# Will this change to a Trainium2 kernel pass its check?

The kernel runs 3 model parts in a row (unet, rnnt, qwen05) on the 8 cores of one Trainium2 chip. It is written with Tile and Bass and kept as a source tree under src/, which a build step joins into one file. The check builds it, runs it in the instruction-level simulator with the race detector on, and compares the outputs with a reference. The source before the change passes.

## The change

~~~diff
--- a/src/unet/attention.py
+++ b/src/unet/attention.py
@@ -1,20 +1,22 @@
 from src.common.matmul import accumulate
 from src.common.shapes import ACT, BF16, D, P
 from src.common.softmax import divided, exponents, turn
-from src.unet.config import HEADS, OWN, ROWS, RUNS, TILES
+from src.unet.config import OWN, ROWS, RUNS, TILES
 class Attention:
     def __init__(self, k, q, k_all, v_all, vec):
         self.k, self.q, self.k_all, self.v_all, self.vec = k, q, k_all, v_all, vec
         self.mix, self.p, self.tot, self.pt = k.sb("mix", [P, TILES, OWN], BF16), {}, {}, {}
-    def scores(self, h):
-        k, (j, half) = self.k, divmod(h, 2)
-        part = slice(half * D, half * D + D)
-        keys = self.k_all[part, :, j * OWN : (j + 1) * OWN].rearrange("p r (i s) -> p i r s", i=RUNS)
-        ps = k.ps("s_ps", [OWN, RUNS, 8, 16], h)
+    def scores(self, j):
+        k, keys = self.k, self.k_all[:, :, j * OWN : (j + 1) * OWN].rearrange("p r (i s) -> p i r s", i=RUNS)
+        ps = [k.ps("s_ps", [OWN, RUNS, 8, 16], half) for half in range(2)]
         for lo, hi in ((0, 4), (4, RUNS)):
-            k.nc.tensor.matmul(ps[:, lo:hi], lhsT=self.q[part, j, :], rhs=keys[:, lo:hi], start=True, stop=True)
-        self.p[h] = k.sb(f"p{h % 3}", [OWN, ROWS], BF16)
-        self.tot[h] = exponents(k, "u", ps[:].rearrange("q i r s -> q (i r s)"), self.p[h][:], h % 3)
+            for half in range(2):
+                part = slice(half * D, half * D + D)
+                k.nc.tensor.matmul(ps[half][:, lo:hi], lhsT=self.q[part, j, :], rhs=keys[part, lo:hi], start=True, stop=True)
+        for half in range(2):
+            h = 2 * j + half
+            self.p[h] = k.sb(f"p{h % 3}", [OWN, ROWS], BF16)
+            self.tot[h] = exponents(k, "u", ps[half][:].rearrange("q i r s -> q (i r s)"), self.p[h][:], h % 3)
     def turned(self, h):
         k = self.k
         k.nc.vector.reciprocal(out=self.tot[h][:], in_=self.tot[h][:])
@@ -35,12 +37,11 @@
             k.nc.tensor.transpose(ps[:], self.pair[:].rearrange("q a d -> q (a d)"), k.consts.ident[:OWN, :OWN])
             k.nc.scalar.activation(out=self.mix[:, j, :], in_=ps[:], func=ACT.Identity, bias=self.vec["b_v"][:, j : j + 1], scale=1.0)
     def run(self):
-        for step in range(HEADS + 2):
-            if step < HEADS:
-                self.scores(step)
-            if 1 <= step <= HEADS:
-                self.turned(step - 1)
-            if step >= 2:
-                self.mixed(step - 2)
+        for j in range(TILES + 1):
+            if j < TILES:
+                self.scores(j)
+            for h in (2 * j - 2, 2 * j - 1) if j else ():
+                self.turned(h)
+                self.mixed(h)
         return self.mix
 
~~~

## Review

The diff moves the score matmuls of two heads into one call of scores and runs turned and mixed for both heads afterwards. This look reads the file of the diff whole, before the change, to ask how p, tot, pt, pair and the PSUM tiles are named, written and read around the hunks.

~~~text
$ cat -n src/unet/attention.py | sed -n '1,60p'
1	from src.common.matmul import accumulate
2	from src.common.shapes import ACT, BF16, D, P
3	from src.common.softmax import divided, exponents, turn
4	from src.unet.config import HEADS, OWN, ROWS, RUNS, TILES
5	class Attention:
6	    def __init__(self, k, q, k_all, v_all, vec):
7	        self.k, self.q, self.k_all, self.v_all, self.vec = k, q, k_all, v_all, vec
8	        self.mix, self.p, self.tot, self.pt = k.sb("mix", [P, TILES, OWN], BF16), {}, {}, {}
9	    def scores(self, h):
10	        k, (j, half) = self.k, divmod(h, 2)
11	        part = slice(half * D, half * D + D)
12	        keys = self.k_all[part, :, j * OWN : (j + 1) * OWN].rearrange("p r (i s) -> p i r s", i=RUNS)
13	        ps = k.ps("s_ps", [OWN, RUNS, 8, 16], h)
14	        for lo, hi in ((0, 4), (4, RUNS)):
15	            k.nc.tensor.matmul(ps[:, lo:hi], lhsT=self.q[part, j, :], rhs=keys[:, lo:hi], start=True, stop=True)
16	        self.p[h] = k.sb(f"p{h % 3}", [OWN, ROWS], BF16)
17	        self.tot[h] = exponents(k, "u", ps[:].rearrange("q i r s -> q (i r s)"), self.p[h][:], h % 3)
18	    def turned(self, h):
19	        k = self.k
20	        k.nc.vector.reciprocal(out=self.tot[h][:], in_=self.tot[h][:])
21	        self.pt[h] = k.sb(f"pt{h % 2}", [P, RUNS, OWN], BF16)
22	        turn(k, self.p.pop(h), RUNS, k.ps("pt_ps", [P, RUNS, OWN], h, dtype=BF16), self.pt[h],
23	             k.nc.vector.tensor_copy if h % 2 else k.nc.scalar.copy)
24	    def mixed(self, h):
25	        k, (j, half) = self.k, divmod(h, 2)
26	        ps = k.ps("mix_ps", [OWN, D])
27	        first = accumulate(k.nc, ps[:], ((self.pt[h][:, i, :], self.v_all[:, i, h * D : h * D + D]) for i in range(RUNS)))
28	        if h == 0:
29	            k.stream.window("values", first)
30	        if half == 0:
31	            self.pair = k.sb(f"pair{j % 2}", [OWN, 2, D], BF16)
32	        divided(k, self.pair[:, half, :], ps[:], self.tot.pop(h)[:])
33	        if half:
34	            ps = k.ps("pair_ps", [P, OWN], dtype=BF16)
35	            k.nc.tensor.transpose(ps[:], self.pair[:].rearrange("q a d -> q (a d)"), k.consts.ident[:OWN, :OWN])
36	            k.nc.scalar.activation(out=self.mix[:, j, :], in_=ps[:], func=ACT.Identity, bias=self.vec["b_v"][:, j : j + 1], scale=1.0)
37	    def run(self):
38	        for step in range(HEADS + 2):
39	            if step < HEADS:
40	                self.scores(step)
41	            if 1 <= step <= HEADS:
42	                self.turned(step - 1)
43	            if step >= 2:
44	                self.mixed(step - 2)
45	        return self.mix
~~~

Lines 16, 17, 21 and 22 show p named by h modulo 3 and popped in turned; under the new order heads 2j-2 and 2j+1 share a name while the older is unturned. From the import at line 3, this look asks how exponents uses its index h modulo 3 and how divided and turn read their arguments.

~~~text
$ cat -n src/common/softmax.py | sed -n '1,40p'
1	from src.common.shapes import ACT, ALU, AX, F32
2	def exponents(k, name, scores, p, slot):
3	    nc, rows = k.nc, scores.shape[0]
4	    low, tot = (k.sb(f"{name}_{n}{slot}", [rows, 1], F32) for n in ("max", "sum"))
5	    nc.vector.tensor_reduce(out=low[:], in_=scores, axis=AX.X, op=ALU.max, negate=True)
6	    nc.scalar.activation(out=p, in_=scores, func=ACT.Exp, bias=low[:], scale=1.0, accum_out=tot[:])
7	    return tot
8	def turn(k, p, blocks, ps, out, copy):
9	    rows = p.shape[0]
10	    for b in range(blocks):
11	        k.nc.tensor.transpose(ps[:, b, :], p[:, b * 128 : b * 128 + 128], k.consts.ident[:rows, :rows])
12	    copy(out[:, :blocks, :], ps[:, :blocks, :])
13	def divided(k, out, mixed, tot):
14	    k.nc.vector.tensor_scalar(out=out, in0=mixed, scalar1=tot, scalar2=None, op0=ALU.mult)
~~~

src/unet/attention.py calls k.sb or k.ps with a name at lines 13, 16, 21 and 26, among others, with an index of the head at the first three. This look asks where sb and ps are defined and where the names s_ps, pt_ps, mix_ps, pair_ps and the p names get their places in the whole of src/.

~~~text
$ grep -rnE 'def (sb|ps)\b|s_ps|pt_ps|mix_ps|pair_ps|["'"'"']p[0-2{]|["'"'"']u["'"'"'{0-2]|["'"'"']pt' src
src/qwen/project.py:9:    return column_sums(k, "rms_ps", sq, n)
src/qwen/attention.py:21:        w, ps = h * EACH + i, k.ps("qs_ps", [ROWS, WINDOWS, CORES, RUN], GROUPS * i + g)
src/qwen/attention.py:33:        turn(k, self.p.pop((i, g)), self.h * EACH + i + 1, k.ps("qpt_ps", [P, WINDOWS, ROWS], dtype=BF16), self.pt[i, g],
src/qwen/attention.py:37:        ps, pair = k.ps("qmix_ps", [ROWS, GROUPS, D]), k.sb(f"q_pair{self.h}", [ROWS, GROUPS, D], BF16)
src/banks.py:2:    "x_ps": (6,), "groups_ps": (0, 1, 2, 3), "vec_ps": (7,), "hc_ps": (6,), "trig_ps": (6,), "out_ps": (7,), "warm_ps": (5,),
src/banks.py:4:    "s_ps": (0, 2), "pt_ps": (4, 5), "mix_ps": (6,), "pair_ps": (7,), "o_ps": (0, 1, 2, 3),
src/banks.py:6:    "kv_ps": (5,), "rms_ps": (6, 5), "krot_ps": (6,), "q_ps": (7,), "qrot_ps": (6,),
src/banks.py:7:    "vt_ps": (6,), "qs_ps": (4, 5, 2, 3), "qpt_ps": (6,), "qmix_ps": (7,), "qback_ps": (7,), "qo_ps": (4,),
src/common/arena.py:15:    def sb(self, name, shape, dtype=F32, at=None):
src/common/arena.py:18:    def ps(self, name, shape, n=0, dtype=F32):
src/common/groupnorm.py:16:        ps = k.ps("groups_ps", [P, 3, P], j)
src/common/kernel.py:8:    def sb(self, *args, **kw):
src/common/kernel.py:10:    def ps(self, *args, **kw):
src/unet/plan.py:8:    ("p0", 1536), ("p1", 1536), ("p2", 1536), ("pt0", 1152), ("pt1", 1152), ("u_max0", 32), ("u_sum0", 32), ("u_max1", 32), ("u_sum1", 32), ("u_max2", 32), ("u_sum2", 32), ("mix", 960), ("pair0", 256), ("pair1", 256), ("rows0", 1280),
src/unet/attention.py:13:        ps = k.ps("s_ps", [OWN, RUNS, 8, 16], h)
src/unet/attention.py:16:        self.p[h] = k.sb(f"p{h % 3}", [OWN, ROWS], BF16)
src/unet/attention.py:17:        self.tot[h] = exponents(k, "u", ps[:].rearrange("q i r s -> q (i r s)"), self.p[h][:], h % 3)
src/unet/attention.py:21:        self.pt[h] = k.sb(f"pt{h % 2}", [P, RUNS, OWN], BF16)
src/unet/attention.py:22:        turn(k, self.p.pop(h), RUNS, k.ps("pt_ps", [P, RUNS, OWN], h, dtype=BF16), self.pt[h],
src/unet/attention.py:26:        ps = k.ps("mix_ps", [OWN, D])
src/unet/attention.py:34:            ps = k.ps("pair_ps", [P, OWN], dtype=BF16)
~~~

Softmax lines 2-7 showed that slot names the max and sum tiles too, so a sum of head 2j+1 shares its name with head 2j-2. The grep put sb and ps at src/common/arena.py:15-18. This look asks what a second sb of a name does to the older tile: reuse, wait or release.

~~~text
$ cat -n src/common/arena.py | sed -n '1,60p'
1	from src.common.shapes import F32, P, nbytes
2	RING = 0, 154368
3	KEEP = 154368, 158528
4	ACTS = 158528, 212480
5	BANK = 2048
6	def lay(start, end, items):
7	    out, at = {}, start
8	    for name, size in items:
9	        out[name], at = at, at + (size + 31) // 32 * 32
10	    assert at <= end, f"plan needs {at - end} bytes more"
11	    return out
12	class Arena:
13	    def __init__(self, sbuf, psum, plan, banks):
14	        self.sbuf, self.psum, self.plan, self.banks = sbuf, psum, plan, banks
15	    def sb(self, name, shape, dtype=F32, at=None):
16	        at = self.plan[name] if at is None else at
17	        return self.sbuf.tile(list(shape), dtype, name=name, tag=name, offset=at)
18	    def ps(self, name, shape, n=0, dtype=F32):
19	        cols, bank = 1, self.banks[name][n % len(self.banks[name])]
20	        for size in shape[1:]:
21	            cols *= size
22	        assert shape[0] <= P and bank * BANK + cols * nbytes(dtype) <= 8 * BANK, name
23	        return self.psum.tile(list(shape), dtype, name=name, tag=f"{name}{bank}", offset=bank * BANK)
~~~

Arena line 17 calls sbuf.tile with name, tag and an offset, taken from the plan unless at is given; line 23 calls psum.tile with name, tag and an offset that follows from the bank. Neither releases a tile itself. This look asks where src/ makes the sbuf and psum pools, and with which kind of pool and arguments.

~~~text
$ grep -rnE 'Arena\(|pool|psum ?=|sbuf ?=|TileContext|release|HEADS|ROWS =|RUNS =|OWN =|TILES =|RUNS, ' src
src/qwen/config.py:5:OWN = EACH * RUN
src/qwen/config.py:7:ROWS = PER * RUN
src/qwen/config.py:9:UNIT_TILES = (128, 128, 128, 128, 96)
src/main.py:18:    with tc.sbuf_pool(name="arena", bufs=1) as sbuf, tc.psum_pool(name="banks", bufs=1) as psum:
src/main.py:19:        run(Kernel(tc, ins, outs, Arena(sbuf, psum, PLAN, BANKS)))
src/rnnt/config.py:2:OWN = STEPS * RUN
src/unet/config.py:1:ROWS, CH, TILES = 768, 640, 5
src/unet/config.py:3:HEADS, RUNS, RUN = 10, 6, 16
src/unet/config.py:4:WIDE, MID, OWN = RUNS * 20, RUNS * 18, RUNS * 16
src/unet/attention.py:4:from src.unet.config import HEADS, OWN, ROWS, RUNS, TILES
src/unet/attention.py:13:        ps = k.ps("s_ps", [OWN, RUNS, 8, 16], h)
src/unet/attention.py:21:        self.pt[h] = k.sb(f"pt{h % 2}", [P, RUNS, OWN], BF16)
src/unet/attention.py:22:        turn(k, self.p.pop(h), RUNS, k.ps("pt_ps", [P, RUNS, OWN], h, dtype=BF16), self.pt[h],
src/unet/attention.py:38:        for step in range(HEADS + 2):
src/unet/attention.py:39:            if step < HEADS:
src/unet/attention.py:41:            if 1 <= step <= HEADS:
src/unet/load.py:7:from src.unet.config import CH, ROWS, RUN, RUNS, VECTORS, WIDE
src/unet/qkv.py:7:from src.unet.config import CH, CHUNKS, COUNT, EPS, OWN, RUNS, SCALE, TILES
src/unet/qkv.py:40:    v_own, v_all = k.sb("v_own", [OWN, CH], BF16), k.sb("v_all", [P, RUNS, CH], BF16)
src/unet/resnet.py:5:from src.unet.config import COUNT, EPS, MID, OWN, RUNS, TILES, WIDE
~~~

src/main.py:18 opens both pools with bufs=1, and src/unet/config.py gives TILES 5, HEADS 10, RUNS 6. This look asks where lib/ handles a tile placed with an offset or tag in such a pool, and where an older tile of that place is released and waited for.

~~~text
$ grep -rnE 'def (tile|sbuf_pool|psum_pool|release\w*|_release\w*|alloc\w*|_alloc\w*)\b|offset.*overlap|overlap.*offset|[Dd]eadlock|released tile|after.*release' lib/concourse
(library or docs, not printed)
~~~

The grep named a tile method at lib/concourse/tile_rust.pyi:111 and :220, a release at :174 and Tile's deadlock exception at lib/concourse/tile_scheduler.py:119-146. This look reads the stubs to ask when a tile with a tag and an offset waits for the older one.

~~~text
$ cat -n lib/concourse/tile_rust.pyi | sed -n '95,174p'
(library or docs, not printed)
~~~

The stub of tile gives its arguments, offset and tag among them, and says nothing of when the older tile is waited for. This look asks where docs/ describe a tag whose single slot is asked for again while instructions of the older tile still follow.

~~~text
$ grep -rnE '[Dd]eadlock|slot.*(releas|wait|free)|releas.*(slot|tile|last)|offset=|bufs=1' docs
(library or docs, not printed)
~~~

The grep pointed to docs/trainium-docs/programming-models/02-tile.md, lines 48-62 on tile offsets and line 206 on a written order that cannot run. This look reads the first passage to ask what a tile placed over an older tile waits for when reads of the older one come later.

~~~text
$ cat -n docs/trainium-docs/programming-models/02-tile.md | sed -n '46,67p'
(library or docs, not printed)
~~~

Line 48 says of tiles placed with offset= that a tile is first written only after every tile that was written before it on the same bytes has been used for the last time. Head 3's exponent on scalar would then need head 0's last use of u_sum0, which needs a scalar.copy written later. This look asks whether src/ fixes the written order and where Attention runs.

~~~text
$ grep -rnE 'manual_schedule|priority|tile_critical|tc\.|Attention\(|reorder|lookahead' src
src/qwen/layer.py:29:        attention = Attention(k, h, q, self.keys[l][: h + 1], self.values[l][: h + 1], self.tables)
src/main.py:18:    with tc.sbuf_pool(name="arena", bufs=1) as sbuf, tc.psum_pool(name="banks", bufs=1) as psum:
src/common/section.py:4:    return [{e: k.tc.alloc_semaphore(f"lane{n}_{e}") for e in ENGINES} for n in range(LANES)]
src/common/section.py:9:        self.guard = k.tc.tile_critical(name=name, done=self.done)
src/common/stream.py:26:        self.sems = [k.tc.alloc_semaphore(f"stream_{n}") for n in range(SEMS)]
src/common/stream.py:35:        with tc.tile_critical(name="load_" + load.name, done={(sem, 16 * len(load.pieces)): [w]}):
src/common/stream.py:36:            behind(k, tc.active_crit_inst, gate)
src/common/batch.py:3:    sem = k.tc.alloc_semaphore(name)
src/common/batch.py:4:    with k.tc.tile_critical(name=name, done={(sem, 16 * len(dmas)): [tile]}):
src/common/batch.py:5:        queued(k, k.tc.active_crit_inst, after)
src/common/order.py:7:        k.tc.add_manual_dep(ins, other.ins.name, SYNC, reason="held back")
src/common/order.py:10:        k.tc.add_manual_dep(ins, other.ins.name, QUEUE, reason="queued")
src/common/order.py:14:    with k.tc.manual_schedule(engines={e.PE, e.Activation, e.DVE, e.SP}):
src/common/exchange.py:8:    with k.tc.collective(replica_groups=ALL, shared_outs=[dst], sems=1, stream=stream) as cc:
src/common/kernel.py:4:        self.tc, self.nc, self.ins, self.outs, self.arena = tc, tc.nc, ins, outs, arena
src/unet/layer.py:33:        return finish(k, x2, Attention(k, q, k_all, v_all, vec).run(), vec)
~~~

src/common/order.py:14 opens manual_schedule for PE, Activation, DVE and SP, and src/unet/layer.py:33 runs Attention. From that line, this look asks whether the code that runs the U-Net layer stands inside that block, by listing with blocks, decorators, yields and imports of order in src/.

~~~text
$ grep -rnE '^ *with |^ *@|yield|import .*\b(order|written|program_order)\b|common\.order|layer\(|^def run|^ +run\(|unet\.layer' src
src/qwen/layer.py:24:        self.queries[h], self.every[h] = yield from project_half(self.k, l, h, self.x[h], self.vec, self.tables)
src/qwen/layer.py:30:        yield from attention.run()
src/qwen/layer.py:32:        yield
src/qwen/layer.py:34:        yield
src/qwen/layer.py:36:        yield from self.project(l, h)
src/qwen/layer.py:37:        yield from self.attend(l, h)
src/qwen/layer.py:42:            yield
src/qwen/layer.py:43:        self.parts[h] = yield from shares(self.k, l, h, hid)
src/qwen/feed.py:28:        yield mm
src/qwen/feed.py:41:            yield
src/qwen/feed.py:44:    yield
src/qwen/project.py:53:    yield
src/qwen/project.py:56:    yield
src/qwen/project.py:61:    yield
src/qwen/attention.py:49:        yield
src/qwen/attention.py:55:            yield
src/qwen/attention.py:57:        yield
src/main.py:18:    with tc.sbuf_pool(name="arena", bufs=1) as sbuf, tc.psum_pool(name="banks", bufs=1) as psum:
src/main.py:19:        run(Kernel(tc, ins, outs, Arena(sbuf, psum, PLAN, BANKS)))
src/schedule.py:2:from src.common.order import by_hand, through
src/schedule.py:8:from src.unet.layer import Unet
src/schedule.py:12:def run(k):
src/schedule.py:15:    with by_hand(k):
src/common/warm.py:1:from src.common.order import queued
src/common/output.py:2:from src.common.order import behind
src/common/stream.py:2:from src.common.order import behind
src/common/stream.py:35:        with tc.tile_critical(name="load_" + load.name, done={(sem, 16 * len(load.pieces)): [w]}):
src/common/batch.py:1:from src.common.order import queued
src/common/batch.py:4:    with k.tc.tile_critical(name=name, done={(sem, 16 * len(dmas)): [tile]}):
src/common/order.py:11:@contextmanager
src/common/order.py:14:    with k.tc.manual_schedule(engines={e.PE, e.Activation, e.DVE, e.SP}):
src/common/order.py:16:        yield
src/common/exchange.py:8:    with k.tc.collective(replica_groups=ALL, shared_outs=[dst], sems=1, stream=stream) as cc:
src/rnnt/layer.py:22:        yield
src/rnnt/layer.py:23:        normed = yield from layer_norm(self.k, x, self.vec)
src/rnnt/layer.py:24:        yield
src/rnnt/layer.py:25:        self.y1[h], rows = yield from mlp(self.k, h, x, normed, self.vec)
src/rnnt/mlp.py:20:    yield
src/rnnt/mlp.py:28:    yield
src/rnnt/mlp.py:42:    yield
(44 lines in all)
~~~

The grep showed that src/schedule.py:15 opens by_hand, imported from src/common/order.py, whose one contextmanager at line 11 precedes the manual_schedule at line 14, and that Unet is imported at line 8. This look asks whether the Unet runs inside that with block.

~~~text
$ cat -n src/schedule.py | sed -n '1,60p'
1	from src.common.consts import Consts
2	from src.common.order import by_hand, through
3	from src.common.stream import Stream
4	from src.qwen.layer import Qwen
5	from src.qwen.load import loads as qwen_loads
6	from src.rnnt.layer import Rnnt
7	from src.rnnt.load import loads as rnnt_loads
8	from src.unet.layer import Unet
9	from src.unet.load import loads as unet_loads
10	from src.windows import WINDOWS
11	A, B = 0, 1
12	def run(k):
13	    pid = k.nc.partition_id()
14	    k.stream = Stream(k, unet_loads(k.ins) + rnnt_loads(k.ins) + qwen_loads(k.ins), WINDOWS)
15	    with by_hand(k):
16	        k.consts = Consts(k)
17	        unet, rnnt, qwen = Unet(k, pid), Rnnt(k, pid), Qwen(k, pid)
18	        unet.begin()
19	        unet.prepare()
20	        unet.first()
21	        rnnt.prepare()
22	        qwen.prepare()
23	        y0, rows0 = unet.run()
24	        rnnt.begin(y0)
25	        rnnt.steps(0, 2)
26	        rows0.turn(y0)
27	        rows0.send()
28	        through(rnnt.finish(A))
29	        qwen.begin(A, rnnt.y1[A])
30	        projections = qwen.project(0, A)
31	        next(projections), next(projections)
32	        rnnt.steps(2, 4)
33	        through(projections)
34	    through(qwen.attend(0, A))
35	    through(rnnt.finish(B))
36	    qwen.begin(B, rnnt.y1[B])
37	    through(qwen.side(0, B))
38	    through(qwen.feed(0, A))
39	    for rows in rnnt.rows:
40	        rows.send()
41	    through(qwen.side(1, A))
42	    through(qwen.feed(0, B))
43	    through(qwen.side(1, B))
44	    through(qwen.feed(1, A))
45	    rows2 = qwen.result(A)
46	    through(qwen.feed(1, B))
47	    rows2.send()
48	    for rows in (rows0, *rnnt.rows, rows2):
49	        rows.store(k.nc.sync, qwen.first["units11"])
50	    qwen.result(B).finish([k.nc.sync, k.nc.scalar])
~~~

The last look showed unet.run at src/schedule.py:23 inside the by_hand block of line 15, along with first and prepare, so the written order likely binds scalar, vector and PE in the attention. With that, does head 3's exponent wait on a copy that stands behind it on scalar, and does the check stop there?

## Verdict

1. The change writes the scores of heads 2j and 2j+1 before turned and mixed of heads 2j-2 and 2j-1. At j=1 the exponents of heads 2 and 3 precede turned(0).
2. Names go by h % 3 (attention.py:16-17, softmax.py:4), so head 3 takes p0, u_max0 and u_sum0 of head 0. Before, scores(3) came at step 3, after mixed(0) at step 2.
3. Arena line 17 places each by fixed offset in a bufs=1 pool; Tile's offset page makes the first write wait for the older tile's last use.
4. u_max0: its last reader is head 0's exponent, already ahead on scalar. p0: its last readers are head 0's PE transposes (softmax.py:11), behind no other PE instructions of the attention than score matmuls. These likely run; no cycle here.
5. s_ps: 768 F32 columns are 3072 bytes, two banks each at 0 and 2 (banks.py:4). No overlap.
6. u_sum0 weighs most. Head 3's activation on scalar writes it (softmax.py:6) and waits for divided(0) on vector (softmax.py:14, attention.py:32). That waits for the mix matmuls (line 27), which read pt0, written by scalar.copy for even h (lines 22-23), behind the activation on scalar.
7. order.py:14 fixes the written order for Activation, and schedule.py:15-23 runs the Unet there. The cycle closes; the build likely refuses with a deadlock. by_hand's own def line was not printed.

Forecast: deadlock.

## The check

~~~text
tile_stack_unet_rnnt_qwen05.py: 41 modules, 1220 lines
E   concourse.bass_interp.DeadlockException: Deadlock detected!
E   Tile kv_all0_1887 (needed by I-1889, InstRemoteDMABroadcastHostgenTriggerAnt from src/common/exchange.py:8) is waiting for a slot of tag 'kv_all0' (without tag= or offset=, a tile's tag is its name) of pool 'arena' (bufs=1); live tiles on the bytes of that tag's free slots: x2_575.
E   Tile kv_all1_2632 (needed by I-2634, InstRemoteDMABroadcastHostgenTriggerAnt from src/common/exchange.py:8) is waiting for a slot of tag 'kv_all1' (without tag= or offset=, a tile's tag is its name) of pool 'arena' (bufs=1); live tiles on the bytes of that tag's free slots: v_all_774.
E   Tile w_qwen_gate1_3425 (needed by I-4467, InstRemoteWaitInc from src/common/stream.py:35) is waiting for a slot of tag 'w_qwen_gate1' (without tag= or offset=, a tile's tag is its name) of pool 'arena' (bufs=1); live tiles on the bytes of that tag's free slots: w_rnnt_in_930.
E   Tile h_all0_2391 (needed by I-2393, InstRemoteDMABroadcastHostgenTriggerAnt from src/common/exchange.py:8) is waiting for a slot of tag 'h_all0' (without tag= or offset=, a tile's tag is its name) of pool 'arena' (bufs=1); live tiles on the bytes of that tag's free slots: k_all_772, q_own_844.
E   Tile u_sum0_910 (needed by I-912, InstActivation from src/common/softmax.py:6) is waiting for a slot of tag 'u_sum0' (without tag= or offset=, a tile's tag is its name) of pool 'arena' (bufs=1); all of that tag's slots are held by u_sum0_889.
E   If the tiles on a line above must be live at the same time, raise bufs= for their tag or give some of them another tag.
E   If tiles on the same bytes must be live at the same time, give one of them other bytes, for example with offset= or a larger ring window.
Core 0 deadlocked waiting for tile slot kv_all0_1887 (space=SB, bytes=131072, tag=Some("kv_all0_arena_95")) in I-1889
Core 0 deadlocked waiting for tile slot kv_all1_2632 (space=SB, bytes=131072, tag=Some("kv_all1_arena_95")) in I-2634
Core 0 deadlocked waiting for tile slot w_qwen_gate1_3425 (space=SB, bytes=1089536, tag=Some("w_qwen_gate1_arena_95")) in I-4467
Core 0 deadlocked waiting for tile slot h_all0_2391 (space=SB, bytes=458752, tag=Some("h_all0_arena_95")) in I-2393
Core 0 deadlocked waiting for tile slot u_sum0_910 (space=SB, bytes=4096, tag=Some("u_sum0_arena_95")) in I-912
(cores stuck: [0]; every core's waits and its program are in check.log)
1 failed
~~~

## Finding the cause

The output answers: u_sum0_910, needed by the activation of softmax.py:6, waits for the slot held by u_sum0_889. The printed plan at src/unet/plan.py:8 gives three sums, maxima and p tiles. This look asks what stands in that list and around it.

~~~text
$ cat -n src/unet/plan.py | sed -n '1,40p'
1	from src.common.arena import lay
2	from src.qwen.plan import REST, SHARED
3	from src.rnnt.plan import FIRST
4	EARLY = [("x_rows", 1280), ("h_c1", 1200), ("y1", 2160), ("h_c2", 1080), ("member", 1280), ("gn_sq", 384), ("xT", 1200)]
5	LATE = [
6	    ("groups", 3840), ("gn_sums", 64), ("gn_own", 64), ("gn_all", 512), ("gn_tot", 64), ("gn_a", 32), ("gn_b", 32), ("gn_t", 32), ("cbias", 32),
7	    ("x2", 1920), ("h3", 960), ("k_own", 960), ("v_own", 1280), ("q_own", 960), ("k_all", 7680), ("v_all", 7680),
8	    ("p0", 1536), ("p1", 1536), ("p2", 1536), ("pt0", 1152), ("pt1", 1152), ("u_max0", 32), ("u_sum0", 32), ("u_max1", 32), ("u_sum1", 32), ("u_max2", 32), ("u_sum2", 32), ("mix", 960), ("pair0", 256), ("pair1", 256), ("rows0", 1280),
9	]
10	PLAN = lay(SHARED[0] + sum(size for _, size in FIRST), SHARED[1], EARLY) | lay(*REST, LATE)
11	PLAN["mask_f"], PLAN["trig_rows"] = PLAN["mix"], PLAN["q_own"]
~~~

The list shows three p, three u_max and three u_sum tiles, without stating its end. Line 10 lays LATE in REST, imported from src/qwen/plan.py, and the sizes of LATE are printed. This look asks how REST, SHARED and FIRST are set, to tell the room left.

~~~text
$ grep -rnE 'REST|SHARED|FIRST|KEEP|ACTS|HALF|ALIVE' src
src/qwen/plan.py:1:from src.common.arena import ACTS, lay
src/qwen/plan.py:2:SHARED = ACTS[0], ACTS[0] + 14976
src/qwen/plan.py:3:REST = SHARED[1], ACTS[1]
src/qwen/plan.py:11:PLAN = lay(*SHARED, [(f"{name}{h}", 3584) for h in range(2) for name in ("part", "parts")]) | lay(*REST, ITEMS)
src/common/arena.py:3:KEEP = 154368, 158528
src/common/arena.py:4:ACTS = 158528, 212480
src/common/stream.py:7:FIRST = [(f"{c}_{tap}", wide(640, 5)) for c in ("c1", "c2") for tap in range(3)] + [("unet_" + n, wide(640, 5)) for n in "kvqo"]
src/common/stream.py:8:FIRST += [("rnnt_in", wide(2560, 5)), ("rnnt_back", wide(2560, 5)), ("rnnt_o", wide(640, 5)), ("rnnt_mup", wide(1280, 5)), ("rnnt_mdown", wide(640, 10))]
src/common/stream.py:9:FIRST += [(f"qwen_{n}{l}", wide(128, 7)) for l in range(2) for n in "kv"]
src/common/stream.py:11:PLACES = lay(*RING, FIRST) | lay(*RING, SECOND)
src/common/consts.py:1:from src.common.arena import KEEP, lay
src/common/consts.py:3:PLAN = lay(*KEEP, [("ident", 256), ("half", 256), ("ones", 256), ("twice", 256), ("b_in", 256), ("warm", 32), ("unet_vec", 272), ("unet_vec_rows", 256), ("rnnt_vec", 256), ("rnnt_vec_rows", 256),
src/rnnt/config.py:3:HALF = OWN // 2
src/rnnt/mlp.py:5:from src.rnnt.config import CH, EPS, HALF, HID, TILES
src/rnnt/mlp.py:7:    nc, out, rows = k.nc, k.sb(f"r_x{h}", [P, TILES, HALF], F32), slice(h * HALF, (h + 1) * HALF)
src/rnnt/mlp.py:8:    nc.vector.tensor_tensor(out=out[:], in0=x[:, :, rows], in1=over_rows(vec["b_o"], HALF), op=ALU.add)
src/rnnt/mlp.py:9:    ps = k.ps("ro_ps", [P, TILES, HALF])
src/rnnt/mlp.py:16:    xb, c = k.sb("r_xb", [P, TILES, HALF], BF16), k.sb("r_c", [P, TILES, HALF], F32)
src/rnnt/mlp.py:21:    sq = k.sb("r_sq", [P, TILES, HALF], BF16)
src/rnnt/mlp.py:24:    v, y, t = (k.sb(n, [P, HALF], F32) for n in ("r_v", "r_y", "r_t"))
src/rnnt/mlp.py:26:    nc.vector.tensor_tensor(out=c[:], in0=c[:], in1=over_rows(vec["g_m"], HALF), op=ALU.mult)
src/rnnt/mlp.py:30:    h = k.sb("r_h", [P, TILES, HALF], BF16)
src/rnnt/mlp.py:31:    nc.vector.tensor_tensor(out=h[:], in0=c[:], in1=over_rows(vec["b_m"], HALF), op=ALU.add)
src/rnnt/mlp.py:34:    nc, hid, half = k.nc, k.sb("r_hid", [P, HID // P, HALF], BF16), HID // P // 2
src/rnnt/mlp.py:36:        ps = k.ps("up_ps", [P, half, HALF], a)
src/rnnt/mlp.py:40:        nc.vector.tensor_tensor(out=part, in0=ps[:], in1=over_rows(bias, HALF), op=ALU.add)
src/rnnt/mlp.py:43:    nc.vector.tensor_tensor(out=x[:], in0=x[:], in1=over_rows(vec["b_mdown"], HALF), op=ALU.add)
src/rnnt/mlp.py:44:    ps = k.ps("down_ps", [P, TILES, HALF])
src/rnnt/mlp.py:47:    y1 = k.sb(f"r_out{n}", [P, TILES, HALF], BF16)
src/rnnt/mlp.py:49:    rows = Rows(k, 1, n, HALF, CH)
src/rnnt/plan.py:2:from src.qwen.plan import SHARED
src/rnnt/plan.py:3:FIRST = [("h_init", 160), ("cell", 320), ("hc_rows", 1280), ("y0", 960)]
src/rnnt/plan.py:4:ITEMS = FIRST + [("trail", 640)] + [(f"{n}{b}", size) for b in range(2) for n, size in (("sig", 576), ("tan", 192), ("prod", 192), ("tcell", 192))]
src/rnnt/plan.py:7:PLAN = lay(*SHARED, ITEMS)
src/unet/plan.py:2:from src.qwen.plan import REST, SHARED
src/unet/plan.py:3:from src.rnnt.plan import FIRST
src/unet/plan.py:10:PLAN = lay(SHARED[0] + sum(size for _, size in FIRST), SHARED[1], EARLY) | lay(*REST, LATE)
~~~

Line 2 of src/unet/plan.py imports REST and SHARED from src/qwen/plan.py. This look reads that file from its top to ask where REST starts and ends in bytes and which other tiles are laid in the same range.

~~~text
$ cat -n src/qwen/plan.py | sed -n '1,50p'
1	from src.common.arena import ACTS, lay
2	SHARED = ACTS[0], ACTS[0] + 14976
3	REST = SHARED[1], ACTS[1]
4	ITEMS = []
5	for h in range(2):
6	    ITEMS += [(f"{name}{h}", size) for name, size in (
7	        ("q_xa", 896), ("q_xb", 896), ("q_xg", 896), ("q_sq", 448), ("q_v", 128), ("q_y", 128), ("q_t", 128), ("q_h", 448),
8	        ("kv_t", 256), ("kv_b", 128), ("k_cos", 128), ("k_sin", 128), ("kv_send", 128), ("kv_all", 1024), ("v_keys", 512),
9	        ("q_q", 448), ("q_mix", 448), ("q_pair", 256), ("h_all", 3584), ("hid", 2560), ("qp", 1024), ("qpt", 896), ("qw_max0", 32), ("qw_sum0", 32), ("qw_max1", 32), ("qw_sum1", 32), ("gate", 1024), ("rows1", 1280))]
10	ITEMS += [("q_f", 896), ("q_b", 448), ("q_cos", 896), ("q_sin", 896)]
11	PLAN = lay(*SHARED, [(f"{name}{h}", 3584) for h in range(2) for name in ("part", "parts")]) | lay(*REST, ITEMS)
12	for h in range(2):
13	    PLAN[f"q_out{h}"] = PLAN[f"q_h{h}"]
14	    PLAN[f"rows2{h}"] = PLAN[f"h_all{h}"]
15	    PLAN[f"v_flat{h}"] = PLAN[f"q_xg{h}"]
16	    for g in range(2):
17	        PLAN[f"qp{h}0{g}"], PLAN[f"qp{h}1{g}"] = PLAN[f"qp{g}"], PLAN[f"hid{h}"] + 1024 * g
18	PLAN["last_rows"] = PLAN["q_xa0"]
~~~

src/qwen/plan.py lays q_f, q_b, q_cos and q_sin last in the same REST range as LATE. Printed sizes put q_f at 35840 to 36736 from its start and the end of rows0 at 35968. This look asks where q_f, q_b, q_cos and q_sin are written and read.

~~~text
$ grep -rnE '"(q_f|q_b|q_cos|q_sin|trig_rows|mask_f|rows0|q_out|rows1)"|q_\{|"q_"|Rows\(' src
src/qwen/layer.py:47:        self.settle(h, "q_out", BF16)
src/qwen/layer.py:48:        rows = Rows(self.k, 2, h, OWN, CH)
src/qwen/project.py:34:    f, lo, hi = k.sb("q_f", [P, PER, OWN], F32), slice(0, D), slice(D, P)
src/qwen/project.py:40:    f, b, q = pair_heads(k, ps, factor), k.sb("q_b", [P, PER, OWN], BF16), k.sb(f"q_q{h}", [P, EACH, PER, RUN], BF16)
src/qwen/project.py:43:    rotate(k, ("q_cos", "q_sin"), b[:], trig[:, 2:4], rot, rot_ps[:], q[:].rearrange("p i m s -> p m i s"),
src/qwen/plan.py:9:        ("q_q", 448), ("q_mix", 448), ("q_pair", 256), ("h_all", 3584), ("hid", 2560), ("qp", 1024), ("qpt", 896), ("qw_max0", 32), ("qw_sum0", 32), ("qw_max1", 32), ("qw_sum1", 32), ("gate", 1024), ("rows1", 1280))]
src/qwen/plan.py:10:ITEMS += [("q_f", 896), ("q_b", 448), ("q_cos", 896), ("q_sin", 896)]
src/qwen/load.py:22:    rows = k.sb("trig_rows", [WINDOWS * RUN, 2, 4, 32], BF16)
src/qwen/load.py:25:    return batch(k, "trig_rows", rows, dmas, [k.nc.sync])
src/qwen/load.py:38:    dram, rows = k.nc.inline_tensor(table, name="qwen_mask"), k.sb("mask_f", [RUN, P], F32)
src/rnnt/mlp.py:49:    rows = Rows(k, 1, n, HALF, CH)
src/unet/output.py:12:    return y0, Rows(k, 0, "", OWN, CH)
src/unet/plan.py:8:    ("p0", 1536), ("p1", 1536), ("p2", 1536), ("pt0", 1152), ("pt1", 1152), ("u_max0", 32), ("u_sum0", 32), ("u_max1", 32), ("u_sum1", 32), ("u_max2", 32), ("u_sum2", 32), ("mix", 960), ("pair0", 256), ("pair1", 256), ("rows0", 1280),
src/unet/plan.py:11:PLAN["mask_f"], PLAN["trig_rows"] = PLAN["mix"], PLAN["q_own"]
~~~

The lines put q_f, q_b and the names q_cos and q_sin in src/qwen/project.py:34-43; src/schedule.py:30-33 makes and runs the first Qwen projection after unet.run. attention.py also opens the window named values at the first mix matmul, now at another place. This look asks which windows src/ opens and what waits on that one.

~~~text
$ grep -rnE 'window|"values"' src
src/qwen/layer.py:28:        k.stream.window(f"keys{l}{h}", first)
src/qwen/feed.py:27:        k.stream.window(f"units{l}{h}_{m}", mm)
src/windows.py:6:    "values": "rnnt_in unet_o rnnt_back rnnt_o rnnt_mup rnnt_mdown qwen_k0 qwen_v0 qwen_q0 qwen_o0",
src/schedule.py:10:from src.windows import WINDOWS
src/common/stream.py:23:    def __init__(self, k, loads, windows):
src/common/stream.py:25:        self.loads, self.windows = {load.name: load for load in loads}, dict(windows)
src/common/stream.py:27:    def window(self, name, gate=None):
src/common/stream.py:28:        for load in self.windows.pop(name, "").split():
src/unet/layer.py:16:        k.stream.window("start")
src/unet/attention.py:31:            k.stream.window("values", first)
src/unet/qkv.py:12:    k.stream.window("norm3", first)
src/unet/resnet.py:49:    k.stream.window("norm1", first)
src/unet/resnet.py:65:    k.stream.window("norm2", first)
~~~

The diff leaves the window call in mixed for head 0. The stream of src/common/stream.py was shown to gate loads with behind at line 36. This look asks what gate a window gives its loads and which instructions wait for it.

~~~text
$ cat -n src/common/stream.py | sed -n '12,60p'
12	class Load:
13	    def __init__(self, name, tiles, n, pieces):
14	        self.name, self.tiles, self.n, self.pieces = name, tiles, n, pieces
15	def matrix(name, w):
16	    (rows, n), pieces = w.shape, []
17	    full, rest = divmod(rows, P)
18	    pieces.append(((slice(0, P), slice(0, full)), w[: full * P, :].rearrange("(t p) n -> p t n", p=P)))
19	    if rest:
20	        pieces.append(((slice(0, rest), slice(full, full + 1)), w[full * P :, :].rearrange("(t p) n -> p t n", t=1)))
21	    return Load(name, full + (rest > 0), n, pieces)
22	class Stream:
23	    def __init__(self, k, loads, windows):
24	        self.k, self.tiles, self.count = k, {}, 0
25	        self.loads, self.windows = {load.name: load for load in loads}, dict(windows)
26	        self.sems = [k.tc.alloc_semaphore(f"stream_{n}") for n in range(SEMS)]
27	    def window(self, name, gate=None):
28	        for load in self.windows.pop(name, "").split():
29	            self._send(self.loads[load], gate)
30	    def _send(self, load, gate):
31	        k, tc = self.k, self.k.tc
32	        w = self.tiles[load.name] = k.sb("w_" + load.name, [P, load.tiles, load.n], BF16, at=PLACES[load.name])
33	        sem = self.sems[self.count % SEMS]
34	        self.count += 1
35	        with tc.tile_critical(name="load_" + load.name, done={(sem, 16 * len(load.pieces)): [w]}):
36	            behind(k, tc.active_crit_inst, gate)
37	            for index, src in load.pieces:
38	                k.nc.sync.dma_start(out=w[index], in_=src).then_inc(sem, 16)
39	    def __getitem__(self, name):
40	        return self.tiles[name]
~~~

The values window is opened at src/unet/attention.py:31 and gates the loads named in src/windows.py:6 on head 0's mix matmul; no scores line calls it. The remaining question is whether a fourth slot of max and sum, with p left at three, lets the build place every instruction and the run pass.

The message names u_sum0_910, needed by the activation I-912 of src/common/softmax.py:6, waiting for the slot held by u_sum0_889. The change makes run call scores(1), which covers heads 2 and 3, before turned and mixed of heads 0 and 1. Four sums then live at once, but exponents still gets h % 3 and src/unet/plan.py:8 holds three. Head 3 takes u_sum0 of head 0, whose last use is divided(0) on vector. That needs head 0's mix matmuls, which need pt0 from scalar.copy. The copy stands behind head 3's activation on scalar in the manual order, so the cycle closes. The p0 slot needs only head 0's transposes on PE, which do not wait for that activation. The other waiting tiles in the output likely follow from this stop.

~~~diff
--- a/src/unet/attention.py
+++ b/src/unet/attention.py
@@ -16,7 +16,7 @@
         for half in range(2):
             h = 2 * j + half
             self.p[h] = k.sb(f"p{h % 3}", [OWN, ROWS], BF16)
-            self.tot[h] = exponents(k, "u", ps[half][:].rearrange("q i r s -> q (i r s)"), self.p[h][:], h % 3)
+            self.tot[h] = exponents(k, "u", ps[half][:].rearrange("q i r s -> q (i r s)"), self.p[h][:], h % 4)
     def turned(self, h):
         k = self.k
         k.nc.vector.reciprocal(out=self.tot[h][:], in_=self.tot[h][:])
--- a/src/unet/plan.py
+++ b/src/unet/plan.py
@@ -5,7 +5,7 @@
 LATE = [
     ("groups", 3840), ("gn_sums", 64), ("gn_own", 64), ("gn_all", 512), ("gn_tot", 64), ("gn_a", 32), ("gn_b", 32), ("gn_t", 32), ("cbias", 32),
     ("x2", 1920), ("h3", 960), ("k_own", 960), ("v_own", 1280), ("q_own", 960), ("k_all", 7680), ("v_all", 7680),
-    ("p0", 1536), ("p1", 1536), ("p2", 1536), ("pt0", 1152), ("pt1", 1152), ("u_max0", 32), ("u_sum0", 32), ("u_max1", 32), ("u_sum1", 32), ("u_max2", 32), ("u_sum2", 32), ("mix", 960), ("pair0", 256), ("pair1", 256), ("rows0", 1280),
+    ("p0", 1536), ("p1", 1536), ("p2", 1536), ("pt0", 1152), ("pt1", 1152), ("u_max0", 32), ("u_sum0", 32), ("u_max1", 32), ("u_sum1", 32), ("u_max2", 32), ("u_sum2", 32), ("mix", 960), ("pair0", 256), ("pair1", 256), ("rows0", 1280), ("u_max3", 32), ("u_sum3", 32),
 ]
 PLAN = lay(SHARED[0] + sum(size for _, size in FIRST), SHARED[1], EARLY) | lay(*REST, LATE)
 PLAN["mask_f"], PLAN["trig_rows"] = PLAN["mix"], PLAN["q_own"]
~~~

The build likely succeeds: head 2j+1 takes the sum of head 2j-3, divided one iteration earlier, and p waits only for transposes on PE. The two new tiles end LATE without moving others and overlap q_f, which is likely written after the attention. The check likely passes.

~~~text
tile_stack_unet_rnnt_qwen05.py: 41 modules, 1220 lines
Relative error of output 0 in the simulator: 2.867e-03
Relative error of output 1 in the simulator: 3.722e-03
Relative error of output 2 in the simulator: 4.186e-03
1 passed
~~~

The fix was run again with one part left out at a time (lines of the changed kernel):
- src/unet/attention.py:19: needed; without it: E   concourse.bass_interp.DeadlockException: Deadlock detected!
- src/unet/plan.py:8: needed; without it: E   KeyError: 'u_max3'

## Why

In the changed src/unet/attention.py, run wrote scores(1), for heads 2 and 3, before turned(0) and mixed(0), while sums were still named by h % 3. Head 3's activation (src/common/softmax.py:6) needed u_sum0, last read by head 0's divided. That division needs the mix matmuls, which read pt0, filled by a scalar.copy written behind that activation on scalar. Tile's scheduler stopped the build, naming u_sum0_910 and its holder u_sum0_889. With h % 4 and u_max3 and u_sum3 in src/unet/plan.py, the check passed; restoring h % 3 alone brought the deadlock back. The runs do not separate u_max from u_sum, since both got the fourth name.

In these runs, the build stopped where a u_sum name was taken again before its previous head's divided was written, and held where that divided was written first.

Read before the verdict: src/unet/attention.py:1-60, src/common/softmax.py:1-40, src/common/arena.py:1-60, lib/concourse/tile_rust.pyi:95-174, docs/trainium-docs/programming-models/02-tile.md:46-67, src/schedule.py:1-60.
